# Will this change to a Trainium2 kernel pass its check?

The kernel runs 3 model parts in a row (lintf, moonenc, read2) on the 8 cores of one Trainium2 chip. It is written with Tile and Bass and kept as a source tree under src/, which a build step joins into one file. The check builds it, runs it in the instruction-level simulator with the race detector on, and compares the outputs with a reference. The source before the change passes.

## The change

~~~diff
--- a/src/common/arena.py
+++ b/src/common/arena.py
@@ -3,11 +3,11 @@
 SIZE = {BF: 2, F32: 4}
 REGIONS = {
     "const": (0, 6400),
-    "mail": (6400, 2048),
-    "moon": (8448, 63232),
-    "table": (71680, 55296),
-    "flip": (126976, 55296),
-    "live": (182272, 30560),
+    "mail": (6400, 3136),
+    "moon": (9536, 63232),
+    "table": (72768, 55296),
+    "flip": (128064, 55296),
+    "live": (183360, 29472),
 }
 TOTAL = 212832
 BANKS = 8
--- a/src/common/norms.py
+++ b/src/common/norms.py
@@ -32,14 +32,17 @@
     nc.vector.scalar_tensor_tensor(
         t.shift[:rows, n:n + 1], t.mv[:rows, n, 0:1], -1.0, t.root[:rows, n:n + 1], op0=Alu.mult, op1=Alu.mult
     ).then_inc(k.shift, 1)
-def scale(k, n, h, x, rows, pool=False):
+def scale(k, n, h, x, rows, engine):
     nc, t = k.nc, k.norm
     root, minus = t.root[:rows, n:n + 1], t.shift[:rows, n:n + 1]
-    (nc.gpsimd if pool else nc.scalar).wait_ge(k.shift, n + 1)
-    if pool:
-        nc.gpsimd.tensor_scalar(h, x, root, minus, op0=Alu.mult, op1=Alu.add).then_inc(k.scaled, 1)
+    if engine is nc.vector:
+        engine.drain()
     else:
-        nc.scalar.activation(h, x, Act.Identity, bias=minus, scale=root).then_inc(k.scaled, 1)
+        engine.wait_ge(k.shift, n + 1)
+    if engine is nc.scalar:
+        engine.activation(h, x, Act.Identity, bias=minus, scale=root).then_inc(k.scaled, 1)
+    else:
+        engine.tensor_scalar(h, x, root, minus, op0=Alu.mult, op1=Alu.add).then_inc(k.scaled, 1)
 def finish(k, done, count, *tensors):
     t = k.norm
     done[(k.stat, count)] = [t.st, t.mv, t.root, t.power, *tensors]
--- a/src/common/warm.py
+++ b/src/common/warm.py
@@ -1,9 +1,9 @@
 from src.common.core import whole
-def inline(k, bank, count):
+def inline(k, bank, count, blocks=4):
     ident = k.const.ident
-    wide = ident[:].rearrange("p (o n) -> p o n", o=1).to_broadcast([128, 4, 128])
+    wide = ident[:].rearrange("p (o n) -> p o n", o=1).to_broadcast([128, blocks, 128])
     for _ in range(count):
-        put = k.nc.tensor.matmul(k.banks[bank][:].rearrange("p (o n) -> p o n", o=4), ident[:], wide, start=True, stop=True)
+        put = k.nc.tensor.matmul(k.banks[bank][:, :128 * blocks].rearrange("p (o n) -> p o n", o=blocks), ident[:], wide, start=True, stop=True)
     return put
 def run(k, bank, count):
     done = {}
--- a/src/lintf/finish.py
+++ b/src/lintf/finish.py
@@ -16,8 +16,8 @@
     with k.tc.tile_critical(name="lintf_finish", done=done):
         half(k, t, 0, done)
         k.nc.tensor.nop().then_inc(k.pace, 1)
-        k.nc.vector.drain()
-        k.nc.vector.tensor_copy(x[:], t.y0[0][:, :416]).then_inc(k.e0, 1)
+        k.nc.scalar.wait_ge(k.mm_d, 1)
+        k.nc.scalar.copy(x[:], t.y0[0][:, :416]).then_inc(k.e0, 1)
         done[(k.e0, 1)] = [t.y0[0], x]
         whole(done)
 def second(k, t):
--- a/src/lintf/norm1.py
+++ b/src/lintf/norm1.py
@@ -7,7 +7,7 @@
         norms.shift(k, i - 1, 128)
         if i >= 4:
             k.nc.gpsimd.wait_ge(k.flip, i - 3)
-        norms.scale(k, i - 1, t.h[:, (i - 1) % 3, :], t.x[i - 1][:], 128, pool=True)
+        norms.scale(k, i - 1, t.h[:, (i - 1) % 3, :], t.x[i - 1][:], 128, k.nc.gpsimd)
 def flip(k, t, i):
     k.nc.tensor.wait_ge(k.scaled, i + 1)
     if i >= 4:
--- a/src/lintf/outproj.py
+++ b/src/lintf/outproj.py
@@ -21,7 +21,7 @@
     nc, n = k.nc, k.norm
     norms.gather(k, 0, 2, OWN, EPS)
     norms.shift(k, 0, OWN)
-    norms.scale(k, 0, t.h2[:, :512], t.res[:, :512], OWN)
+    norms.scale(k, 0, t.h2[:, :512], t.res[:, :512], OWN, nc.scalar)
     nc.vector.drain()
     nc.vector.tensor_scalar(t.h2[:, 512:], t.res[:, 512:], n.root[:OWN, 0:1], n.shift[:OWN, 0:1],
                             op0=Alu.mult, op1=Alu.add).then_inc(k.e0, 1)
--- a/src/lintf/plan.py
+++ b/src/lintf/plan.py
@@ -23,11 +23,11 @@
         ("va", "live", 12288, (128, 6, 2, 65), BF),
         ("mix", "live", 13856, (128, 6, 128), BF),
         ("mixT", "mail", 0, (128, 8, 6, 16), BF),
-        ("mixA", "live", 16928, (128, 8, 96), BF),
-        ("res", "live", 24640, (96, 1024), F32),
+        ("mixA", "live", 15392, (128, 8, 96), BF),
+        ("res", "live", 24448, (96, 1024), F32),
         *((f"h2T{c}", "mail", 768 * c, (128, 4, 96), BF) for c in range(2)),
-        ("xr", "live", 18496, (96, 1024), BF),
-        ("h2", "live", 20544, (96, 1024), BF),
+        ("xr", "live", 18304, (96, 1024), BF),
+        ("h2", "live", 20352, (96, 1024), BF),
         *((f"y0_{c}", "flip", 16384 + 1024 * c, (96, 512), BF) for c in range(2)),
     ])
     t.x = [getattr(t, f"x{i}") for i in range(6)]
--- a/src/moonenc/enter.py
+++ b/src/moonenc/enter.py
@@ -50,10 +50,10 @@
     k.nc.gpsimd.memset(t.hd_q[:, :, HEAD:AUG], 0.0).then_inc(k.e0, 1)
     k.nc.gpsimd.wait_ge(k.mm, 3)
     k.nc.gpsimd.memset(t.qM[:], 0.0).then_inc(k.e1, 1)
-def run(k, t, l):
+def run(k, t, l, rows):
     nc, done, c, b = k.nc, {}, k.const, k.banks
     with k.tc.tile_critical(name=f"moon_enter{l}", done=done):
-        norm.run(k, t, "moonenc_g_a", l, 0, 0, 0)
+        norm.run(k, t, rows[:, :WIDTH], "moonenc_g_a", l, 0, 0, 0, 14)
         clear(k, t)
         norm.ready(k, 0, 0)
         for n in range(3):
@@ -68,7 +68,7 @@
         rest(k, t, 1)
         flip(k, t, 1)
         keep_queries(k, t)
-        norms.finish(k, done, 1, t.x)
+        norms.finish(k, done, 1, rows)
         done[(k.flip, 4)] = [t.h, t.hd_k, t.hd_q, c.ident, b[3], b[4], b[5], b[6], b[7]]
         done[(k.flip_a, 1)] = [b[7]]
         done[(k.flip_a, 2)] = [t.kT, b[3]]
--- a/src/moonenc/layer.py
+++ b/src/moonenc/layer.py
@@ -2,9 +2,9 @@
 from src.common.core import BF
 from src.moonenc import enter
 from src.moonenc import attend as second
-def enter_and_share(k, t, l):
+def enter_and_share(k, t, l, rows):
     with exchange.open_(k, 3, t.kA, t.vA) as cc:
-        enter.run(k, t, l)
+        enter.run(k, t, l, rows)
         keys = exchange.gather(cc, 0, t.kA[:], t.kT[:], "R p k t -> S p R k t")
         values = 0
         for i in range(6):
--- a/src/moonenc/mlp.py
+++ b/src/moonenc/mlp.py
@@ -17,7 +17,7 @@
                            Act.Gelu_apprx_tanh).then_inc(k.mm_a, 1)
 def run(k, t, l):
     nc = k.nc
-    norm.run(k, t, "moonenc_g_m", l, 6, 5, 1)
+    norm.run(k, t, t.x[:], "moonenc_g_m", l, 6, 5, 1, 9)
     norm.ready(k, 5, 1)
     nc.scalar.preload_act_table(Act.Gelu_apprx_tanh)
     for g in range(3):
--- a/src/moonenc/norm.py
+++ b/src/moonenc/norm.py
@@ -1,14 +1,13 @@
 from src.common import constants, flips, norms, warm
 from src.moonenc.config import EPS, KP, KT, OWN
-WARM = 9
 BANKS = (7, 5)
-def run(k, t, gain, l, flipped, left_a, left_d):
+def run(k, t, x, gain, l, flipped, left_a, left_d, idle):
     nc = k.nc
     gains = constants.column(k, gain, 4 * l)
-    norms.stats(k, 0, t.x[:], OWN, EPS)
+    norms.stats(k, 0, x, OWN, EPS)
     norms.shift(k, 0, OWN)
-    norms.scale(k, 0, t.h[:], t.x[:], OWN)
-    warm.inline(k, 6, WARM)
+    norms.scale(k, 0, t.h[:], x, OWN, nc.vector)
+    warm.inline(k, 6, idle)
     nc.tensor.wait_ge(k.scaled, 1)
     for g in range(2):
         nc.tensor.wait_ge((k.flip_a, k.flip_d)[g], (left_a, left_d)[g])
--- a/src/moonenc/plan.py
+++ b/src/moonenc/plan.py
@@ -21,15 +21,15 @@
         ("inv", "live", 13344, (96, 8), F32),
         ("qT", "live", 13376, (128, 8, 96), BF),
         ("h", "live", 14912, (96, 416), BF),
-        ("hT", "live", 16064, (128, 4, 96), BF),
+        ("hT", "live", 15872, (128, 4, 96), BF),
         ("qM", "live", 14912, (128, 8, 96), BF),
-        ("x", "live", 16832, (96, 416), F32),
-        ("turn", "live", 18496, (96, 4, 8, 16, 2), F32),
-        ("kB", "live", 18496, (128, 4, 6, 128), BF),
-        ("gT", "live", 18496, (128, 13, 96), BF),
-        ("pT", "live", 24640, (128, 8, 3, 96), BF),
-        ("tab", "live", 29248, (96, 2, 16, 2), F32),
-        ("raw", "live", 29504, (96, 2, 16), BF),
+        ("x", "live", 16640, (96, 416), F32),
+        ("turn", "live", 18304, (96, 4, 8, 16, 2), F32),
+        ("kB", "live", 18304, (128, 4, 6, 128), BF),
+        ("gT", "live", 18304, (128, 13, 96), BF),
+        ("pT", "live", 24448, (128, 8, 3, 96), BF),
+        ("tab", "live", 29056, (96, 2, 16, 2), F32),
+        ("raw", "live", 29312, (96, 2, 16), BF),
         ("mix", "live", 0, (96, 416), BF),
         ("mT", "live", 832, (KP, 4, 96), BF),
         ("y1", "live", 14912, (96, 416), BF),
--- a/src/moonenc/scores.py
+++ b/src/moonenc/scores.py
@@ -1,10 +1,12 @@
-from src.common import flips
+from src.common import flips, warm
 from src.common.core import Alu, AX
 from src.moonenc.config import HEAD, OWN, PAD
 def multiply(k, t, n):
     p, u, half = n // 4, n % 2, n // 2 % 2
     if n >= 3:
         k.nc.tensor.wait_ge(k.score_d, n - 2)
+    if n % 2 == 0:
+        warm.inline(k, n % 3, 1, blocks=3)
     out = k.banks[n % 3][:OWN, :384].rearrange("p (r t) -> p r t", r=4)
     k.nc.tensor.matmul(out, t.qT[:, 2 * p + u, :], t.kA[:, 4 * half:4 * half + 4, p, :], start=True, stop=True).then_inc(k.score, 1)
     if n == 8:
--- a/src/read2/plan.py
+++ b/src/read2/plan.py
@@ -17,20 +17,20 @@
         ("hid", "moon", 21760, (128, 192), BF),
         ("hidT", "moon", 22144, (96, 2, 128), BF),
         ("xT", "mail", 1664, (128, 5, 16), BF),
-        ("xA", "moon", 22816, (128, 8, 5, 16), BF),
+        ("xA", "mail", 1856, (128, 8, 5, 16), BF),
         ("xK", "moon", 24096, (128, 5, 128), BF),
         ("sq", "moon", 25376, (128, 5, 128), BF),
         ("yT", "mail", 0, (128, 8, 5, 16), BF),
         ("yA", "moon", 27936, (128, 8, 5, 16), BF),
         ("z", "moon", 29216, (128, 5, 16), F32),
-        ("zT", "mail", 1824, (128, 5, 16), BF),
-        ("hA", "moon", 29696, (128, 8, 5, 16), BF),
+        ("zT", "mail", 1664, (128, 5, 16), BF),
+        ("hA", "mail", 1856, (128, 8, 5, 16), BF),
         ("hf", "moon", 30976, (128, 6, 128), BF),
         ("mx", "moon", 32512, (128, GROUPS), F32),
         ("sums", "moon", 32576, (128, GROUPS), F32),
         ("neg", "moon", 32640, (128, 4), F32),
         ("alpha", "moon", 32672, (128, 4), F32),
-        ("st", "mail", 1984, (128, 2), F32),
+        ("st", "mail", 1824, (128, 2), F32),
         ("sA", "moon", 32736, (128, 8, 2), F32),
         ("wt", "moon", 32800, (128, 8), F32),
         ("all", "moon", 32832, (128, 8), F32),
--- a/src/schedule.py
+++ b/src/schedule.py
@@ -38,13 +38,13 @@
     moonenc_prepare.run(k, mt)
     lintf.finish(k, lt, mt.x)
     n = weights.run("load_table4", n, tables[4:], pace=3)
-    moonenc.enter_and_share(k, mt, 0)
+    moonenc.enter_and_share(k, mt, 0, lt.y0[0])
     lintf.rest(k, lt)
     y0 = lintf.keep_rows(k, lt)
     table.run(k, rt, 3)
     moonenc.attend(k, mt, 0)
     n = weights.run("load_moon1", n, moonenc_plan.mlp_loads(mt, ins, 1) + tables[:2] + moonenc_plan.qkvo_loads(mt, ins, 1), pace=4)
-    moonenc.enter_and_share(k, mt, 1)
+    moonenc.enter_and_share(k, mt, 1, mt.x)
     table.run(k, rt, 4)
     table.run(k, rt, 5)
     moonenc.attend(k, mt, 1)
~~~

## Review

Nothing has been printed yet except the change itself, which moves arena regions and tiles, puts the moonenc norm scale and the x copy on other engines, and adds warm matmuls. In which order does schedule.py run the stages, and which lines stand between lintf.finish, enter_and_share and lintf.rest?

~~~text
$ cat -n src/schedule.py | sed -n '1,64p'
1	from src.common import constants, core, exchange, norms, stream, warm
2	from src.lintf import layer as lintf
3	from src.lintf import plan as lintf_plan
4	from src.moonenc import layer as moonenc
5	from src.moonenc import plan as moonenc_plan
6	from src.moonenc import prepare as moonenc_prepare
7	from src.read2 import layer as read2
8	from src.read2 import plan as read2_plan
9	from src.read2 import table
10	def run(tc, ins, outs):
11	    k = core.Core(tc)
12	    k.const, k.norm = constants.place(k), norms.place(k)
13	    lt, mt, rt = lintf_plan.place(k), moonenc_plan.place(k), read2_plan.place(k)
14	    with tc.manual_schedule():
15	        program(k, lt, mt, rt, ins, outs)
16	    k.close()
17	def program(k, lt, mt, rt, ins, outs):
18	    weights = stream.Stream(k)
19	    tables = read2_plan.table_loads(rt, ins)
20	    weights.vectors("load_vectors", constants.early_loads(k.const, ins))
21	    n = weights.run("load_first", 0, lintf_plan.first_loads(lt, ins), queues=2)
22	    pid = k.nc.sync.partition_id()
23	    norms.prepare(k)
24	    constants.prepare(k)
25	    n = weights.run("load_lintf", n, lintf_plan.later_loads(lt, ins) + moonenc_plan.qkvo_loads(mt, ins, 0))
26	    small = lintf_plan.own_loads(lt, ins, pid) + constants.late_loads(k.const, ins) + moonenc_plan.angle_loads(mt, ins, pid)
27	    n = weights.run("load_small", n, small)
28	    lintf.attend_and_share(k, lt)
29	    warm.run(k, 3, 9)
30	    constants.turn_late(k)
31	    lintf.project_and_share(k, lt)
32	    warm.run(k, 4, 20)
33	    up, dn = moonenc_plan.mlp_loads(mt, ins, 0)[:2], moonenc_plan.mlp_loads(mt, ins, 0)[2:]
34	    n = weights.run("load_moon0", n, up, pace=1)
35	    n = weights.run("load_table2", n, dn + tables[2:4], pace=2)
36	    lintf.expand_and_share(k, lt)
37	    table.run(k, rt, 2)
38	    moonenc_prepare.run(k, mt)
39	    lintf.finish(k, lt, mt.x)
40	    n = weights.run("load_table4", n, tables[4:], pace=3)
41	    moonenc.enter_and_share(k, mt, 0)
42	    lintf.rest(k, lt)
43	    y0 = lintf.keep_rows(k, lt)
44	    table.run(k, rt, 3)
45	    moonenc.attend(k, mt, 0)
46	    n = weights.run("load_moon1", n, moonenc_plan.mlp_loads(mt, ins, 1) + tables[:2] + moonenc_plan.qkvo_loads(mt, ins, 1), pace=4)
47	    moonenc.enter_and_share(k, mt, 1)
48	    table.run(k, rt, 4)
49	    table.run(k, rt, 5)
50	    moonenc.attend(k, mt, 1)
51	    n = weights.run("load_read", n, read2_plan.mlp_loads(rt, ins), pace=5)
52	    read2.fold(k, rt)
53	    read2.enter_and_share(k, rt, mt.x)
54	    moonenc.round_rows(k, mt)
55	    table.run(k, rt, 0)
56	    read2.gate_and_share(k, rt)
57	    table.run(k, rt, 1)
58	    read2.sum_and_share(k, rt)
59	    warm.run(k, 4, 16)
60	    every = read2.read_and_share(k, rt, [y0, mt.y1])
61	    for rows, out in zip(every, outs):
62	        exchange.store_rows(k, rows, out)
63	    warm.run(k, 2, 16)
64	    read2.finish(k, rt, outs[2])
~~~

schedule.py answers the order: lintf.finish line 39, enter_and_share line 41, lintf.rest line 42. Which engine and which semaphore do stats, shift and scale use, and which tiles does finish release?

~~~text
$ cat -n src/common/norms.py | sed -n '1,48p'
1	from src.common.core import Act, Alu, F32
2	def place(k):
3	    return k.arena.place_all("norm", [
4	        ("st", "const", 5824, (128, 6, 2, 6), F32),
5	        ("mv", "const", 6112, (128, 6, 2), F32),
6	        ("root", "const", 6176, (128, 6), F32),
7	        ("shift", "const", 6208, (128, 6), F32),
8	        ("power", "const", 6240, (128, 1), F32),
9	    ])
10	def prepare(k):
11	    k.nc.vector.memset(k.norm.power[:], -0.5)
12	def piece(k, n, c, x, rows):
13	    k.nc.vector.bn_stats(k.norm.st[:rows, n, c, :], x)
14	def gather(k, n, parts, rows, eps):
15	    nc, t = k.nc, k.norm
16	    nc.vector.drain()
17	    nc.vector.bn_aggr(t.mv[:rows, n, :], t.st[:rows, n, :parts, :])
18	    nc.vector.drain()
19	    nc.vector.tensor_scalar_add(t.root[:rows, n:n + 1], t.mv[:rows, n, 1:2], eps).then_inc(k.stat, 1)
20	    nc.gpsimd.wait_ge(k.stat, n + 1)
21	    nc.gpsimd.tensor_tensor(t.root[:rows, n:n + 1], t.root[:rows, n:n + 1], t.power[:rows, :], op=Alu.pow).then_inc(k.rsq, 1)
22	def stats(k, n, x, rows, eps):
23	    width = x.shape[-1]
24	    parts = 2 if width > 512 else 1
25	    step = width // parts
26	    for c in range(parts):
27	        piece(k, n, c, x[:, c * step:(c + 1) * step], rows)
28	    gather(k, n, parts, rows, eps)
29	def shift(k, n, rows):
30	    nc, t = k.nc, k.norm
31	    nc.vector.wait_ge(k.rsq, n + 1)
32	    nc.vector.scalar_tensor_tensor(
33	        t.shift[:rows, n:n + 1], t.mv[:rows, n, 0:1], -1.0, t.root[:rows, n:n + 1], op0=Alu.mult, op1=Alu.mult
34	    ).then_inc(k.shift, 1)
35	def scale(k, n, h, x, rows, pool=False):
36	    nc, t = k.nc, k.norm
37	    root, minus = t.root[:rows, n:n + 1], t.shift[:rows, n:n + 1]
38	    (nc.gpsimd if pool else nc.scalar).wait_ge(k.shift, n + 1)
39	    if pool:
40	        nc.gpsimd.tensor_scalar(h, x, root, minus, op0=Alu.mult, op1=Alu.add).then_inc(k.scaled, 1)
41	    else:
42	        nc.scalar.activation(h, x, Act.Identity, bias=minus, scale=root).then_inc(k.scaled, 1)
43	def finish(k, done, count, *tensors):
44	    t = k.norm
45	    done[(k.stat, count)] = [t.st, t.mv, t.root, t.power, *tensors]
46	    done[(k.rsq, count)] = [t.root, t.power]
47	    done[(k.shift, count)] = [t.mv, t.root, t.shift]
48	    done[(k.scaled, count)] = [t.root, t.shift, *tensors]
~~~

norms.py shows shift on vector and scale on scalar or gpsimd. The moon tiles of the change were printed only as a fragment. Which moonenc tiles lie in live and in other regions, with which offsets?

~~~text
$ cat -n src/moonenc/plan.py | sed -n '1,57p'
1	import concourse.bass as bass
2	from src.common.core import BF, F32
3	from src.moonenc.config import KP
4	def place(k):
5	    rows = [(f"w_{n}{l}", "moon", 3328 * j, (KP, 4, 416), BF) for j, n in enumerate("qkvo") for l in range(2)]
6	    for l in range(2):
7	        at = 13312 + 24960 * l
8	        rows += [
9	            (f"w_up{l}", "moon", at, (KP + 1, 4, 1664), BF),
10	            (f"w_dn{l}", "moon", at + 13312, (128, 13, 416), BF),
11	            (f"b_dn{l}", "moon", at + 24128, (1, 416), BF),
12	        ]
13	    return k.arena.place_all("moon", rows + [
14	        ("kT", "mail", 0, (128, 4, 96), BF),
15	        ("v", "mail", 768, (96, 8, 53), BF),
16	        ("kA", "live", 0, (128, 8, 4, 96), BF),
17	        ("vA", "live", 6144, (128, 6, 8, 53), BF),
18	        ("hd_k", "live", 11232, (96, 8, 64), BF),
19	        ("hd_q", "live", 12256, (96, 8, 64), BF),
20	        ("mx", "live", 13280, (96, 8, 2), F32),
21	        ("inv", "live", 13344, (96, 8), F32),
22	        ("qT", "live", 13376, (128, 8, 96), BF),
23	        ("h", "live", 14912, (96, 416), BF),
24	        ("hT", "live", 16064, (128, 4, 96), BF),
25	        ("qM", "live", 14912, (128, 8, 96), BF),
26	        ("x", "live", 16832, (96, 416), F32),
27	        ("turn", "live", 18496, (96, 4, 8, 16, 2), F32),
28	        ("kB", "live", 18496, (128, 4, 6, 128), BF),
29	        ("gT", "live", 18496, (128, 13, 96), BF),
30	        ("pT", "live", 24640, (128, 8, 3, 96), BF),
31	        ("tab", "live", 29248, (96, 2, 16, 2), F32),
32	        ("raw", "live", 29504, (96, 2, 16), BF),
33	        ("mix", "live", 0, (96, 416), BF),
34	        ("mT", "live", 832, (KP, 4, 96), BF),
35	        ("y1", "live", 14912, (96, 416), BF),
36	    ])
37	def weight(t, name, l):
38	    return getattr(t, f"{name}{l}")
39	def loads(t, ins, l):
40	    return qkvo_loads(t, ins, l) + mlp_loads(t, ins, l)
41	def qkvo_loads(t, ins, l):
42	    out = []
43	    for n in "kvqo":
44	        w = weight(t, f"w_{n}", l)
45	        out.append((w, w[:], ins[f"moonenc_w_{n}"][l].rearrange("(p k) n -> p k n", p=KP)))
46	    return out
47	def mlp_loads(t, ins, l):
48	    up, dn, bd = (weight(t, n, l) for n in ("w_up", "w_dn", "b_dn"))
49	    return [
50	        (up, up[:KP], ins["moonenc_w_up"][l].rearrange("(p k) n -> p k n", p=KP)),
51	        (up, up[KP:, 3, :], ins["moonenc_b_up"][l].rearrange("(o n) -> o n", o=1)),
52	        (dn, dn[:], ins["moonenc_w_down"][l].rearrange("(k p) n -> p k n", p=128)),
53	        (bd, bd[:], ins["moonenc_b_down"][l].rearrange("(o n) -> o n", o=1)),
54	    ]
55	def angle_loads(t, ins, pid):
56	    return [(t.raw, t.raw[16 * i:16 * i + 16, j, :], ins[n][bass.ds(pid * 16 + 128 * i, 16), :])
57	            for j, n in enumerate(("moonenc_cos", "moonenc_sin")) for i in range(6)]
~~~

Hazards named: semaphores reset, y0[0] read by vector, mixA against x and hT, xA against hA in mail, xT against zT, and warm writes in score banks. The plan left open how a gather moves mail tiles into the gathered tiles. What does exchange.py do in open_, gather and store_rows, and what does it wait on?

~~~text
$ cat -n src/common/exchange.py | sed -n '1,16p'
1	CORES = [list(range(8))]
2	def open_(k, sems, *buffers):
3	    return k.tc.collective(replica_groups=CORES, shared_outs=[b[:] for b in buffers], sems=sems)
4	def gather(cc, n, into, source, pattern, sent=None):
5	    return cc.remote_dma_broadcast_einops(into, source, remote_sem=cc.sems[n], repeat=pattern, local_sem=cc.sems[sent] if sent else None)
6	def scatter(cc, n, into, source, pattern, sent=None):
7	    return cc.remote_dma_broadcast_einops(into, source, remote_sem=cc.sems[n], rearrange=pattern, local_sem=cc.sems[sent] if sent else None)
8	def arrived(cc, n, gain, *buffers):
9	    cc.wait_inc(cc.sems[n], gain, acquire=[b[:] for b in buffers])
10	def left(k, cc, n, sends, *sources):
11	    cc.wait_inc(cc.sems[n], sends * k.nc.gpsimd.remote_dma_broadcast_local_sem_inc, acquire_for_writing=[s[:] for s in sources],
12	                block_collective=True)
13	def store_rows(k, every, out):
14	    rows = out.rearrange("(i r a) n -> r i a n", i=6, r=8)
15	    for r in range(8):
16	        k.nc.sync.dma_start(out=rows[r], in_=every[r].rearrange("(i a) n -> i a n", i=6))
~~~

exchange.py answers: each gather runs inside a collective with shared_outs. The change moves xA and hA of read2 into mail, where both would begin at 1856, and lays zT over xT. Which lines of src name xA, hA, xT, zT, st or y0, over the whole tree?

~~~text
$ grep -rnE '\.(xA|hA|xT|zT|st|sA|yA|yT|y0|mixA|mixT)\b' src
src/common/norms.py:13:    k.nc.vector.bn_stats(k.norm.st[:rows, n, c, :], x)
src/common/norms.py:17:    nc.vector.bn_aggr(t.mv[:rows, n, :], t.st[:rows, n, :parts, :])
src/common/norms.py:45:    done[(k.stat, count)] = [t.st, t.mv, t.root, t.power, *tensors]
src/read2/layer.py:7:    with exchange.open_(k, 1, t.xA) as cc:
src/read2/layer.py:9:        gain = exchange.gather(cc, 0, t.xA[:], t.xT[:], "R p k a -> S p R k a")
src/read2/layer.py:10:        exchange.arrived(cc, 0, gain, t.xA)
src/read2/layer.py:12:    with exchange.open_(k, 1, t.yA) as cc:
src/read2/layer.py:14:        gain = exchange.scatter(cc, 0, t.yA[:], t.yT[:], "R p S k a -> S p R k a")
src/read2/layer.py:15:        exchange.arrived(cc, 0, gain, t.yA)
src/read2/layer.py:17:    with exchange.open_(k, 1, t.hA) as cc:
src/read2/layer.py:19:        gain = exchange.gather(cc, 0, t.hA[:], t.zT[:], "R p k a -> S p R k a")
src/read2/layer.py:20:        exchange.arrived(cc, 0, gain, t.hA)
src/read2/layer.py:23:    with exchange.open_(k, 2 + len(rows), t.sA, t.oA, *every) as cc:
src/read2/layer.py:28:        stats = exchange.gather(cc, 0, t.sA[:], t.st[:], "R p n -> S p R n")
src/read2/layer.py:30:        exchange.arrived(cc, 0, stats, t.sA)
src/read2/readout.py:9:    nc.vector.tensor_copy(t.xK[:].rearrange("p k (r a) -> p k r a", r=8), t.hA[:].rearrange("p r k a -> p k r a")).then_inc(k.e3, 1)
src/read2/readout.py:81:        nc.vector.scalar_tensor_tensor(t.st[:, 1:2], t.st[:, 1:2], t.alpha[:, c:c + 1], t.tiny[:, c:c + 1], op0=Alu.mult, op1=Alu.add)
src/read2/readout.py:83:        nc.vector.tensor_reduce(t.st[:, 1:2], new, axis=AX.X, op=Alu.add)
src/read2/readout.py:85:        nc.vector.tensor_scalar(t.st[:, 0:1], t.neg[:, c:c + 1], -1.0, None, op0=Alu.mult).then_inc(k.e1, 1)
src/read2/readout.py:133:    done[(k.e3, 6)] = [t.hA, t.xK, t.hf, k.const.cols]
src/read2/readout.py:142:    done[(k.e1, 1)] = [t.st]
src/read2/merge.py:5:    nc.vector.tensor_reduce(t.tiny[:, 0:1], t.sA[:, :, 0], axis=AX.X, op=Alu.max, negate=True).then_inc(k.e0, 1)
src/read2/merge.py:7:    nc.scalar.activation(t.wt[:], t.sA[:, :, 0], Act.Exp, bias=t.tiny[:, 0:1]).then_inc(k.e1, 1)
src/read2/merge.py:9:    nc.vector.tensor_tensor(t.all[:], t.wt[:], t.sA[:, :, 1], op=Alu.mult)
src/read2/merge.py:30:        done[(k.e0, 1)] = [t.sA]
src/read2/merge.py:31:        done[(k.e1, 1)] = [t.sA, t.tiny]
src/read2/merge.py:32:        done[(k.e2, 8)] = [t.sA, t.wt, t.all, t.tiny, t.diag, k.const.ident]
src/read2/gate.py:16:    nc.vector.tensor_copy(t.xK[:].rearrange("p k (r a) -> p k r a", r=8), t.xA[:].rearrange("p r k a -> p k r a")).then_inc(k.e0, 1)
src/read2/gate.py:48:        dst = t.yT[:, :, first:first + count, :].rearrange("p s k a -> p k s a")
src/read2/gate.py:57:        done[(k.e0, 1)] = [t.xA]
src/read2/gate.py:64:        done[(k.pv_d, 1)] = [t.yT, b[3]]
src/read2/gate.py:65:        done[(k.pv_a, 1)] = [t.yT, b[4]]
src/read2/enter.py:15:        flips.copy_out(nc.vector, t.xT[:].rearrange("p k a -> p (k a)"), k.half(0)[:, :KT * OWN]).then_inc(k.flip_d, 1)
src/read2/enter.py:19:        done[(k.flip_d, 1)] = [t.xT, b[0]]
src/read2/gather.py:5:        nc.vector.tensor_reduce(t.z[:], t.yA[:].rearrange("p r k a -> p k a r"), axis=AX.X, op=Alu.add)
src/read2/gather.py:7:        nc.vector.tensor_tensor(t.zT[:], t.z[:], t.xT[:], op=Alu.add).then_inc(k.e0, 1)
src/read2/gather.py:8:        done[(k.e0, 1)] = [t.yA, t.xT, t.z, t.zT]
src/lintf/mix.py:22:    den = k.norm.st[:, c, 0, :].rearrange("p (i h) -> p i h", i=3)
src/lintf/mix.py:29:    wide = k.norm.st[:, c, 0, :].rearrange("p (i h o) -> p i h o", i=3, o=1).to_broadcast([128, 3, 2, HEAD])
src/lintf/mix.py:41:    dst = t.mixT[:, :, 3 * c:3 * c + 3, :].rearrange("p s i a -> p i s a")
(53 lines in all)
~~~

exchange.py left open how Tile orders a peer write into shared_outs and how done entries release tiles inside tile_critical. Where in lib/concourse are collective, tile_critical and shared_outs defined?

~~~text
$ grep -rnE 'def collective|def tile_critical|shared_outs|def wait_inc|acquire_for_writing' lib/concourse
(library or docs, not printed)
~~~

The grep over src shows vector reading xA at gate.py line 16 and gather.py line 7 adding z and xT into zT; the grep in lib pointed to tile.py lines 629 to 755. What does Tile require before a send source is overwritten or a shared_outs buffer is received into?

~~~text
$ cat -n lib/concourse/tile.py | sed -n '612,690p'
(library or docs, not printed)
~~~

tile.py lines 633 to 636 say that Tile assigns a send without local_sem one from its small set of semaphores for finished DMAs, which bears on zT over xT. How do the docs describe done, entry waits and the clearing of semaphores in tile_critical?

~~~text
$ grep -rnE 'done=|tile_critical.*(clear|reset|sem)|overlapping|alloc_sbuf_tensor_at|manual_schedule' docs
(library or docs, not printed)
~~~

The change shows moonenc/mlp.py with norm.run, flipped 6, left 5 and 1. Which waits and writes of x, h and hT does mlp.py hold?

~~~text
$ cat -n src/moonenc/mlp.py | sed -n '1,35p'
1	from src.common.core import Act, Alu
2	from src.moonenc import norm
3	from src.moonenc.config import GROUPS, KP, KT, OWN, WIDTH
4	from src.moonenc.plan import weight
5	def up(k, t, l, g):
6	    w, (first, last) = weight(t, "w_up", l), GROUPS[g]
7	    for m in range(first, last):
8	        for kk in range(KT):
9	            rows = KP + (kk == KT - 1)
10	            put = k.nc.tensor.matmul(k.banks[1 + g][:, OWN * (m - first):OWN * (m - first + 1)], w[:rows, kk, 128 * m:128 * m + 128],
11	                                     t.hT[:rows, kk, :], start=kk == 0, stop=kk == KT - 1)
12	    put.then_inc(k.mm, 1)
13	def gelu(k, t, g):
14	    first, last = GROUPS[g]
15	    k.nc.scalar.wait_ge(k.mm, 18 + g)
16	    k.nc.scalar.activation(t.gT[:, first:last, :].rearrange("p m t -> p (m t)"), k.banks[1 + g][:, :OWN * (last - first)],
17	                           Act.Gelu_apprx_tanh).then_inc(k.mm_a, 1)
18	def run(k, t, l):
19	    nc = k.nc
20	    norm.run(k, t, "moonenc_g_m", l, 6, 5, 1)
21	    norm.ready(k, 5, 1)
22	    nc.scalar.preload_act_table(Act.Gelu_apprx_tanh)
23	    for g in range(3):
24	        up(k, t, l, g)
25	        gelu(k, t, g)
26	    nc.scalar.preload_act_table(Act.Exp)
27	    out, w = k.banks[4][:OWN, :WIDTH], weight(t, "w_dn", l)
28	    nc.tensor.matmul(out, k.const.ones[:1, :OWN], weight(t, "b_dn", l)[:], start=True, stop=False)
29	    for g, (first, last) in enumerate(GROUPS):
30	        nc.tensor.wait_ge(k.mm_a, g + 1)
31	        for m in range(first, last):
32	            put = nc.tensor.matmul(out, t.gT[:, m, :], w[:, m, :], start=False, stop=m == 12)
33	    put.then_inc(k.mm, 1)
34	    nc.vector.wait_ge(k.mm, 21)
35	    nc.vector.tensor_tensor(t.x[:], out, t.x[:], op=Alu.add).then_inc(k.mm_d, 1)
~~~

mlp.py line 11 reads hT one row beyond KP at kk 3, so a bias row must persist at 16448 to 16640, where qM ends and mixA lies. Where does prepare.py write that row and the other persistent pieces?

~~~text
$ cat -n src/moonenc/prepare.py | sed -n '1,20p'
1	from src.common.core import whole
2	from src.moonenc.config import HEAD, KP
3	def run(k, t):
4	    nc, done = k.nc, {}
5	    with k.tc.tile_critical(name="moon_prepare", done=done):
6	        for j in range(2):
7	            for e in range(2):
8	                put = nc.gpsimd.tensor_copy(t.tab[:, j, :, e], t.raw[:, j, :])
9	        put.then_inc(k.e0, 1)
10	        nc.gpsimd.memset(t.hd_q[:], 0.0)
11	        nc.gpsimd.memset(t.qT[:], 0.0)
12	        nc.gpsimd.memset(t.hd_k[:], 0.0)
13	        nc.gpsimd.memset(t.v[:], 1.0).then_inc(k.e1, 1)
14	        nc.gpsimd.wait_ge(k.e1, 1)
15	        nc.gpsimd.memset(t.hT[96:, 3, :], 1.0)
16	        nc.gpsimd.memset(t.hd_k[:, :, HEAD:HEAD + 1], 1.0).then_inc(k.e1, 1)
17	        done[(k.e0, 1)] = [t.tab, t.raw]
18	        done[(k.e1, 2)] = [t.hd_q, t.qT, t.hd_k, t.v, t.hT]
19	        whole(done)
20	assert KP >= 96
~~~

The grep in docs pointed to 02-tile.md lines 118 to 176 on critical sections with done. Which rules there govern aliases, tensors left out of done and semaphore counts of a section?

~~~text
$ cat -n docs/trainium-docs/programming-models/02-tile.md | sed -n '135,176p'
(library or docs, not printed)
~~~

schedule.py lines 42 to 43 run lintf.rest and keep_rows after the first enter, and the reader of mixA stays open. What do mixA and y0[0] meet in lintf/layer.py, and which tiles are opened there?

~~~text
$ cat -n src/lintf/layer.py | sed -n '1,32p'
1	from src.common import exchange
2	from src.common.core import BF
3	from src.lintf import attend, mlp, outproj
4	from src.lintf import finish as last
5	def attend_and_share(k, t):
6	    with exchange.open_(k, 1, t.mixA) as cc:
7	        attend.run(k, t)
8	        gain = exchange.scatter(cc, 0, t.mixA[:], t.mixT[:].rearrange("p s i a -> p s (i a)"), "R p S t -> S p R t")
9	        exchange.arrived(cc, 0, gain, t.mixA)
10	def project_and_share(k, t):
11	    with exchange.open_(k, 2, *t.h2A) as cc:
12	        outproj.run(k, t)
13	        gains = [exchange.gather(cc, c, t.h2A[c][:], t.h2T[c][:], "R p k t -> S p R k t") for c in range(2)]
14	        for c in range(2):
15	            exchange.arrived(cc, c, gains[c], t.h2A[c])
16	def expand_and_share(k, t):
17	    with exchange.open_(k, 2, t.part) as cc:
18	        mlp.run(k, t)
19	        gain = 0
20	        for i in range(6):
21	            gain += exchange.scatter(cc, 0, t.part[16 * i:16 * i + 16], t.yp[i][:], "R (S a) n -> S a R n", sent=1)
22	        exchange.arrived(cc, 0, gain, t.part)
23	        exchange.left(k, cc, 1, 6, *t.yp)
24	def finish(k, t, x):
25	    last.first(k, t, x)
26	def rest(k, t):
27	    last.second(k, t)
28	def keep_rows(k, t):
29	    rows = k.nc.dram_tensor("y0_mine", [96, 1024], BF)
30	    for c in range(2):
31	        k.nc.sync.dma_start(out=rows[:, 512 * c:512 * c + 512], in_=t.y0[c][:])
32	    return rows
~~~

layer.py, prepare.py and schedule.py answer: mixA is filled in the stage of schedule.py line 28, and the bias row is written in that of line 38. In 02-tile.md, the values in done= count from the entry of the section, and the count of a listed semaphore runs on until the context closes. The engine tests in the new scale compare with nc.vector and nc.scalar by identity, which the printed lines have not settled; this stays open and is weighed as likely harmless. Does the changed kernel pass the build, the race detector and the comparison?

## Verdict

1. The change moves regions, puts xA and hA in mail, zT over xT, mixA lower, scales on vector, copies x on scalar and adds warm matmuls.
2. Weightiest risk, the bias row: prepare.py 15 sets hT kk 3 once. hT starts at 15872 and a column takes 192 bytes, so kk 3 is 16448 to 16640. qM, 14912 + 1536, ends at 16448; x starts at 16640. mixA covers the row, but layer.py 7 to 9 fills it before prepare, and by 02-tile.md 154 Tile orders accesses to aliases (tensors that alloc_sbuf_tensor_at put on shared bytes under different names) outside a section body and at its edges. The row survives.
3. hA over xA: gate.py 16 reads xA and line 57 lists it; whether the next arrivals in hA wait for that read stays open. zT over xT: gather.py 7 adds in place; the send of xT has no local_sem, so Tile assigns it a semaphore for finished DMAs.
4. y0[0]: stat and scaled list rows. By 02-tile.md 157 the count of a semaphore listed in done= runs on until the context closes.
5. Scale on vector: the drain covers shift, and the rsq wait covers root.
6. From n 3 on, the warm matmuls follow the score_d wait.
7. Open: identity of nc.scalar and nc.vector, likely one object each.

Forecast: passes.

## The check

~~~text
tile_stack_lintf_moonenc_read2.py: 43 modules, 1718 lines
Relative error of output 0 in the simulator: 3.072e-03
Relative error of output 1 in the simulator: 3.531e-03
Relative error of output 2 in the simulator: 9.626e-03
1 passed
~~~

## What the pass rests on

The check passed, with the largest relative error 9.626e-03, so the bias row of hT survives beside qM, though a pass does not show why. Which KP does moonenc/config.py set, so that the row read by mlp.py line 11 lies among the rows set to one?

~~~text
$ cat -n src/moonenc/config.py | sed -n '1,9p'
1	EPS = 1e-5
2	LAYERS = 2
3	OWN, WIDTH = 96, 416
4	KT, KP = 4, 104
5	HEADS, HEAD, PAD = 8, 52, 64
6	TURN = 32
7	SCALE = 0.138675049
8	AUG = HEAD + 1
9	GROUPS = ((0, 5), (5, 10), (10, 13))
~~~

No writer of moonenc's hT beyond prepare.py line 15 has been printed, and the whole tree has not been searched for one. Which lines of src name t.hT or t.qM, so that no later write restores the bias row?

~~~text
$ grep -rnE 't\.hT\b|t\.qM\b|"hT"|"qM"|def gain_out|def copy_out' src
src/common/flips.py:8:def copy_out(engine, dst, src):
src/common/flips.py:10:def gain_out(engine, dst, src, gain, bias=None):
src/moonenc/norm.py:20:            put = flips.gain_out(engine, t.hT[:KP, n, :], k.half(BANKS[g])[:KP, j * OWN:(j + 1) * OWN], gains[:KP, n:n + 1])
src/moonenc/weigh.py:14:        put = k.nc.tensor.matmul(k.banks[3 + n % 3][:, OWN * j:OWN * j + OWN], t.kB[:, p, i, :], t.qM[:, 2 * p + u, :],
src/moonenc/mlp.py:11:                                     t.hT[:rows, kk, :], start=kk == 0, stop=kk == KT - 1)
src/moonenc/plan.py:24:        ("hT", "live", 15872, (128, 4, 96), BF),
src/moonenc/plan.py:25:        ("qM", "live", 14912, (128, 8, 96), BF),
src/moonenc/enter.py:11:        put = k.nc.tensor.matmul(k.banks[n][:OWN, :WIDTH], t.hT[:KP, kk, :], w[:, kk, :], start=kk == 0, stop=kk == KT - 1)
src/moonenc/enter.py:52:    k.nc.gpsimd.memset(t.qM[:], 0.0).then_inc(k.e1, 1)
src/moonenc/enter.py:75:        done[(k.flip_a, 3)] = [t.hT, c.late_f, t.qT, b[4]]
src/moonenc/enter.py:77:        done[(k.flip_d, 2)] = [t.hT, c.late_f, t.qT, b[4]]
src/moonenc/enter.py:79:        done[(k.e1, 1)] = [t.qM]
src/moonenc/enter.py:80:        done[(k.mm, 3)] = [t.hT, *(weight(t, "w_" + n, l) for n in "qkv"), b[0], b[1], b[2]]
src/moonenc/scores.py:31:        put = flips.copy_out(k.nc.scalar, t.qM[rows, 2 * p + u, :], k.half(7)[rows, :OWN])
src/moonenc/prepare.py:15:        nc.gpsimd.memset(t.hT[96:, 3, :], 1.0)
src/moonenc/prepare.py:18:        done[(k.e1, 2)] = [t.hd_q, t.qT, t.hd_k, t.v, t.hT]
src/moonenc/attend.py:50:    done[(k.flip_a, 6)] = [t.qM, t.mT, t.hT, c.late_f, b[7]]
src/moonenc/attend.py:51:    done[(k.flip_d, 2)] = [t.mT, t.hT, c.late_f, b[5]]
src/moonenc/attend.py:53:    done[(k.mm, 17)] = [t.kB, t.qM, t.mT, weight(t, "w_o", l)]
src/moonenc/attend.py:54:    done[(k.mm, 21)] = [t.hT, t.gT, weight(t, "w_up", l), weight(t, "w_dn", l), weight(t, "b_dn", l), c.ones, *b[:6]]
src/lintf/norm1.py:19:    flips.copy_out(k.nc.scalar, t.hT[:, :, 128 * i:128 * i + 128], src).then_inc(k.flip_a, 1)
src/lintf/plan.py:6:        ("hT", "table", 12288, (128, 8, 768), BF),
src/lintf/attend.py:67:    done[(k.flip_a, 8)] = [t.hT, b[0], b[1], b[2], b[3], t.mixT]
src/lintf/attend.py:71:    done[(k.mm, 4)] = [t.hT, t.w_g, b[0], b[1], b[4], b[5]]
src/lintf/attend.py:72:    done[(k.val, 2)] = [t.hT, t.w_g, c.ones, t.rows, b[2], b[6]]
src/lintf/qkv.py:11:        put = k.nc.tensor.matmul(ps[:, :384], t.w_g[:, which, n, :], t.hT[:, n, c * 384:c * 384 + 384], start=n == 0, stop=n == KT - 1)
src/lintf/qkv.py:19:            nc.tensor.matmul(out, t.hT[:, n, at:at + 128], t.w_g[:, 2, n, :], start=n == 0, stop=False)
~~~

config.py sets KP to 104, so partition 104 at kk 3 is the row that mlp.py line 11 reads, and the grep over src shows prepare.py line 15 as its writer while norm.py line 20 stops at KP. Does the kernel still pass when hT starts one 32-byte step lower?

The offset 15872 puts column kk 3 of hT at 16448, exactly where qM ends. The bias row on partition 104, set once by prepare.py line 15, therefore survives the memset of qM at enter.py line 52. With hT at 15840 that column starts at 16416, so its first 32 bytes are zeroed in the first enter section, and no later write through hT restores them. mlp.py line 11 then reads bytes last written through qM, which should end in a bad read.

~~~diff
--- a/src/moonenc/plan.py
+++ b/src/moonenc/plan.py
@@ -21,7 +21,7 @@
         ("inv", "live", 13344, (96, 8), F32),
         ("qT", "live", 13376, (128, 8, 96), BF),
         ("h", "live", 14912, (96, 416), BF),
-        ("hT", "live", 15872, (128, 4, 96), BF),
+        ("hT", "live", 15840, (128, 4, 96), BF),
         ("qM", "live", 14912, (128, 8, 96), BF),
         ("x", "live", 16640, (96, 416), F32),
         ("turn", "live", 18304, (96, 4, 8, 16, 2), F32),
~~~

Likely a bad read: the build should succeed, and in the simulator the matmul of mlp.py line 11 should read hT bytes on partition 104 that qM last wrote, reported as potentially conflicting with moon_qM.

~~~text
tile_stack_lintf_moonenc_read2.py: 43 modules, 1718 lines
E   concourse.bass_interp.WorkerFailure: Worker process crashed during simulation: 1 (exit code 1), 2 (exit code 1), 3 (exit code 1), 4 (exit code 1), 5 (exit code 1), 6 (exit code 1), 7 (exit code 1), 8 (exit code 1)
E   Worker 1 raised RuntimeError: Attempt to read data for sbuf tensor timed_kernel/moon_hT_176 (id: 89) accessed memory that's potentially conflicting with
E     - timed_kernel/moon_qM_177 (debug: Some(OpDebugInfo(OpDebugInfoData { op_name: None, tensorizer_id: None, filename: Some("tile_stack_lintf_moonenc_read2.py"), lineno: Some(31), bass_funcname: Some("common_arena__Arena.place"), kernel_name: Some("test_tile_stack_lintf_moonenc_read2:timed_kernel"), 
E    [len(self.mem_ids) = 152]
E   caused by RuntimeError: in instruction I-1930: OpDebugInfo(OpDebugInfoData { op_name: None, tensorizer_id: None, filename: Some("tile_stack_lintf_moonenc_read2.py"), lineno: Some(980), bass_funcname: Some("moonenc_mlp__up"), kernel_name: Some("test_tile_stack_lintf_moonenc_read2:timed_kernel"), 
E   (The other workers' errors are in this exception's `raised`, and on stderr.)
1 failed
~~~

## Why

In src/moonenc/plan.py the changed hT starts at 15872, so its column kk 3 starts at 16448, where qM ends. The ones that prepare.py line 15 sets on partition 104 of that column thus lie clear of the qM writes in enter.py line 52 and scores.py line 31, and mlp.py line 11 reads them. With only hT moved to 15840 the run failed: worker 1 reported a read of moon_hT, in moonenc_mlp__up, as potentially conflicting with moon_qM. The message does not say which qM write came last. The runs do not isolate the vector scale, the scalar copy, the mail placements or the warm matmuls. Where that column began at or above the end of qM (16640 before the change, 16448 after) the kernel passed; where it began below, at 16416, the read failed.

Read before the verdict: src/schedule.py:1-64, src/common/norms.py:1-48, src/moonenc/plan.py:1-57, src/common/exchange.py:1-16, lib/concourse/tile.py:612-690, src/moonenc/mlp.py:1-35, src/moonenc/prepare.py:1-20, docs/trainium-docs/programming-models/02-tile.md:135-176, src/lintf/layer.py:1-32.
